# Will this change to a Trainium2 kernel pass its check?

The kernel runs 3 model parts in a row (internvit, dcn, santa) on the 8 cores of one Trainium2 chip. It is written with Tile and Bass and kept as a source tree under src/, which a build step joins into one file. The check builds it, runs it in the instruction-level simulator with the race detector on, and compares the outputs with a reference. The source before the change passes.

## The change

~~~diff
--- a/src/common/norms.py
+++ b/src/common/norms.py
@@ -1,4 +1,4 @@
-from src.common.kinds import ACT, ALU
+from src.common.kinds import ACT, ALU, repeat
 from src.common.tables import LN_EXP
 def row_stats(nc, stats, x, parts, mv=None, width=512):
     for j in parts:
@@ -12,4 +12,35 @@
     nc.scalar.activation(out, scratch, ACT.Exp, scale=-0.5)
 def center_scale(nc, out, x, mean, inv):
     nc.vector.tensor_scalar(out, x, mean, inv, ALU.subtract, ALU.mult)
+class ColumnNorm:
+    def __init__(self, env, x, ps, inv, center, square, eps, group=8):
+        self.env, self.nc, self.x, self.ps, self.inv, self.eps = env, env.nc, x, ps, inv, eps
+        self.center, self.square = center, square
+        self.chunks = x.shape[1]
+        self.groups = [slice(g, g + group) for g in range(0, self.chunks, group)]
+        self.weights = env.consts.mean[self.chunks * 128][:]
+    def _mean(self, i, x, chunks):
+        for c in range(chunks.start, chunks.stop):
+            last = self.nc.tensor.matmul(self.ps[:, i, :], self.weights, x[:, c, :], start=c == 0, stop=c == self.chunks - 1)
+        return last
+    def mean(self):
+        return [self._mean(0, self.x, g) for g in self.groups][-1]
+    def squares(self, engine="act"):
+        for g in self.groups:
+            mean, c, sq = repeat(self.ps[:, 0, :], 1, g.stop - g.start), self.center[:, g, :], self.square[:, g, :]
+            self.nc.vector.tensor_sub(c, self.x[:, g, :], mean)
+            if engine == "act":
+                self.nc.scalar.activation(sq, c, ACT.Square)
+            else:
+                self.nc.vector.tensor_mul(sq, c, c)
+    def variance(self):
+        for g in self.groups:
+            self._mean(1, self.square, g)
+        rstd(self.env, self.inv[:, 0, :], self.ps[:, 1, :], self.eps, self.inv[:, 1, :])
+    def gain(self, gain):
+        for g in self.groups:
+            self.nc.vector.tensor_mul(self.center[:, g, :], self.center[:, g, :], gain[:, g, :])
+    def scale(self, out, tokens=slice(None)):
+        inv = repeat(self.inv[:, 0, tokens], 1, self.chunks)
+        self.nc.vector.tensor_mul(out, self.center[:, :, tokens], inv)
 
--- a/src/internvit/back.py
+++ b/src/internvit/back.py
@@ -1,40 +1,33 @@
 from src.common import warm
+from src.common.exchange import pieces
+from src.common.tables import LN_EXP
 from src.internvit import finish, mlp
+from src.internvit.config import CHUNKS
 from src.internvit.front import Project
 def send_part(env, half):
     env.exchange.scatter(env.sb[f"iv_recv{half}"][:], env.sb[f"iv_part{half}"][:].rearrange("p s n t -> p s (n t)"))
 def first_half(env):
     banks = env.banks.ids("iv_mlp")
     second, up = Project(env, 1, env.banks.ring("iv_second")), mlp.Up(env, 0, banks)
+    first, second_piece = pieces(CHUNKS)
     for m in range(4):
-        up.multiply(m, 0)
-    up.multiply(0, 1)
-    up.spread(banks[4:6])
-    up.norm(0)
-    for m in (1, 2, 3):
-        up.multiply(m, 1)
-        up.norm(m)
+        up.multiply(m, first)
     second.project(0)
     second.project(1)
-    second.x1()
-    env.stream.enter("iv_down0", depth=8, after=["iv_xgall1"], upto="sa_wup_7")
-    mlp.down(env, 0, banks[5:] + banks[:3], range(0, 4))
-    second.mean()
-    mlp.down(env, 0, (banks[3], banks[5]), range(4, 6))
-    second.variance()
-    mlp.down(env, 0, banks[:2], range(6, 8), ("dve", "dve"))
+    up.multiply(0, second_piece)
+    second.center()
+    up.multiply(1, second_piece)
+    second.send()
+    for m in range(4):
+        if m > 1:
+            up.multiply(m, second_piece)
+        up.gelu(m)
+    mlp.down(env, 0, banks[5:] + banks[:5])
     send_part(env, 0)
-    second.keep()
 def second_half(env):
     banks = env.banks.ids("iv_mlp")
-    up = mlp.Up(env, 1, banks[1:])
-    up.multiply(0)
-    up.multiply(1)
-    up.spread((banks[5], banks[0]))
-    up.multiply(2)
-    up.multiply(3)
-    for m in range(4):
-        up.norm(m)
+    mlp.up(env, 1, banks[1:])
+    env.tables.use(LN_EXP)
     finish.scale(env, 0, finish.total(env, 0, env.banks.ring("iv_small")))
     for piece in (0, 1):
         env.exchange.gather_piece(env.sb["dcn_xT"][:], env.sb["iv_yT0"][:], piece)
--- a/src/internvit/finish.py
+++ b/src/internvit/finish.py
@@ -8,5 +8,5 @@
     accumulate(env.nc, ps[:].rearrange("p c t -> p (c t)"), pairs)
     return ps
 def scale(env, half, ps):
-    add_scaled(env, env.vectors.cols("internvit_ls_m"), ps, env.sb[f"iv_xbb{half}"], env.sb[f"iv_yT{half}"], range(CHUNKS))
+    add_scaled(env, "internvit_ls_m", ps, env.sb[f"iv_xbb{half}"], env.sb[f"iv_yT{half}"], range(CHUNKS))
 
--- a/src/internvit/fold.py
+++ b/src/internvit/fold.py
@@ -1,15 +1,11 @@
-from src.common.kinds import ALU
 from src.common.matmul import accumulate
 from src.internvit.config import CHUNKS
-def columns(env):
-    for i, name in enumerate(("g_m", "b_m")):
-        env.nc.vector.tensor_copy(env.sb["iv_gb"][:, :, i], env.vectors.cols(f"internvit_{name}"))
-def coefficients(env, ring):
-    nc, coef = env.nc, env.sb["iv_coef"]
-    ps = ring.next([128, 4, 2])
+def bias_column(env):
+    env.nc.vector.tensor_copy(env.sb["iv_bm"][:], env.vectors.cols("internvit_b_m"))
+def bias(env, ring):
+    nc, sb, vec = env.nc, env.sb, env.vectors
+    ps = ring.next([128, 4])
     for m in range(4):
-        cols = slice(m * 128, (m + 1) * 128)
-        accumulate(nc, ps[:, m, :], [(env.stream.chunk("iv_wup", c)[:, cols], env.sb["iv_gb"][:, c, :]) for c in range(CHUNKS)])
-    nc.vector.tensor_scalar(coef[:, :, 0], ps[:, :, 0], -1.0, None, ALU.mult)
-    nc.vector.tensor_add(coef[:, :, 1], ps[:, :, 1], env.vectors.cols("internvit_b_up"))
+        accumulate(nc, ps[:, m : m + 1], [(env.stream.chunk("iv_wup", c)[:, m * 128 : (m + 1) * 128], sb["iv_bm"][:, c : c + 1]) for c in range(CHUNKS)])
+    nc.vector.tensor_add(sb["iv_bup"][:], ps[:], vec.cols("internvit_b_up"))
 
--- a/src/internvit/front.py
+++ b/src/internvit/front.py
@@ -5,19 +5,21 @@
     def __init__(self, env, half, ring):
         self.env, self.half, self.ring, self.ps = env, half, ring, []
     def project(self, part):
+        self.ps.append(self.ring.next([128, 4, 64]))
+        proj.project(self.env, self.half, self.ps[part], part)
+    def center(self):
+        self.norm = proj.Norm(self.env, self.half, self.ring)
+        self.norm.center()
+    def send(self):
         sb, half = self.env.sb, self.half
-        self.ps.append(self.ring.next([128, 4, 64]))
-        proj.project(self.env, half, self.ps[part], part)
-        self.env.exchange.gather_piece(sb[f"iv_xgall{half}"][:], sb[f"iv_xg{half}"][:], part)
-    def x1(self):
-        proj.keep(self.env, self.half, self.ps, "xb", "x1")
-    def mean(self):
-        self.statistics = proj.Statistics(self.env, self.half, self.ring)
-        self.statistics.mean()
-    def variance(self):
-        self.statistics.variance()
-    def keep(self):
-        proj.keep(self.env, self.half, self.ps, "xbb", "xbb")
+        full, mine = sb[f"iv_h2all{half}"][:], sb[f"iv_h2{half}"][:]
+        self.norm.scale()
+        if half == 0:
+            for piece in (0, 1):
+                self.env.exchange.gather_piece(full, mine, piece)
+        else:
+            self.env.exchange.gather(full, mine, "R p c t -> S p R c t")
+        proj.keep(self.env, half, self.ps)
 def vectors(env, ring):
     for page in (0, 1):
         env.vectors.turn(page, ring)
@@ -67,23 +69,21 @@
     sb = env.sb
     env.exchange.scatter(sb[f"iv_mixr{half}"][:], sb["iv_mixT"][:, half])
     if half == 0:
-        env.stream.enter("iv_attend0", depth=8, after=["iv_mixr0"], upto="dcn_wd3_2")
+        env.stream.enter("iv_attend0", depth=8, after=["iv_mixr0"], upto="dcn_wd3_7")
     else:
-        env.stream.enter("iv_up0", depth=8, after=["iv_mixr1"], upto="sa_wup_4")
-def load_behind_first(env):
-    env.stream.enter("iv_attend0", depth=8, after=["iv_xgall0"], upto="dcn_wd3_5")
+        env.stream.enter("iv_up0", depth=8, after=["iv_h2all0", "iv_mixr1"], upto="sa_wup_7")
 def attention(env, units, steps, folds):
     first = Project(env, 0, units)
     steps |= {
         6: [lambda: vectors(env, units)],
-        7: [lambda: proj.scaled_biases(env), lambda: fold.columns(env)],
+        7: [lambda: proj.scaled_biases(env), lambda: fold.bias_column(env)],
         17: [lambda: send_mix(env, 0)],
         20: [lambda: proj.residual(env, 0, units)],
         22: [lambda: first.project(0)],
-        23: [lambda: first.project(1), first.x1, lambda: load_behind_first(env)],
-        25: [first.mean],
-        27: [first.variance],
-        28: [first.keep, lambda: proj.residual(env, 1, units)],
+        23: [lambda: first.project(1)],
+        25: [first.center],
+        27: [first.send],
+        28: [lambda: proj.residual(env, 1, units)],
     }
     for k in range(TICKS):
         units.tick(k)
@@ -91,8 +91,9 @@
             step()
     units.finish()
     send_mix(env, 1)
-    fold.coefficients(env, units)
-    warm.keep(env, env.banks.ids("iv_warm")[0], 5, env.sb["iv_mixT"][:, 0])
+    warm.keep(env, env.banks.ids("iv_warm")[0], 6, env.sb["iv_mixT"][:, 0])
+    fold.bias(env, units)
+    warm.keep(env, env.banks.ids("iv_warm")[0], 13, env.sb["iv_mixT"][:, 0])
     for step in folds:
         step()
 
--- a/src/internvit/mlp.py
+++ b/src/internvit/mlp.py
@@ -1,8 +1,5 @@
 from src.common import evac
-from src.common.kinds import ALU
-from src.common.exchange import pieces
 from src.common.pipeline import Group
-from src.common.spread import spread
 from src.internvit.config import CHUNKS
 ALL = slice(None)
 def weights(env, name):
@@ -11,31 +8,30 @@
     def __init__(self, env, half, banks):
         self.env, self.half = env, half
         self.ps = [env.banks.take(b, [128, 512]) for b in banks[:4]]
-    def multiply(self, m, part=None):
-        xg, cols = self.env.sb[f"iv_xgall{self.half}"], slice(m * 128, (m + 1) * 128)
-        for c in range(CHUNKS) if part is None else pieces(CHUNKS)[part]:
-            lhsT = self.env.stream.chunk("iv_wup", c)[:, cols]
-            self.env.nc.tensor.matmul(self.ps[m][:], lhsT, xg[:, :, c, :], start=c == 0, stop=c == CHUNKS - 1)
-    def spread(self, banks):
-        env = self.env
-        for k, (name, bank) in enumerate(zip(("iv_mean", "iv_inv_m"), banks)):
-            ps = env.banks.take(bank, [128, 8, 64])
-            spread(env, ps[:], env.sb[f"iv_stats{self.half}"][:, :, k, :])
-            env.nc.scalar.copy(env.sb[name][:], ps[:].rearrange("p r t -> p (r t)"))
-    def norm(self, m):
-        sb, pre = self.env.sb, self.env.sb[f"iv_pre{m % 2}"][:]
-        self.env.nc.vector.scalar_tensor_tensor(pre, sb["iv_mean"][:], sb["iv_coef"][:, m, 0:1], self.ps[m][:], ALU.mult, ALU.add)
-        self.env.nc.vector.tensor_mul(pre, pre, sb["iv_inv_m"][:])
-        evac.gelu(self.env, sb[f"iv_hid{self.half}_{m}"][:], pre, sb["iv_coef"][:, m, 1:2])
-def down(env, half, banks, chunks=range(CHUNKS), engines=("dve", "act")):
+    def multiply(self, m, chunks=range(CHUNKS)):
+        h2 = self.env.sb[f"iv_h2all{self.half}"]
+        for c in chunks:
+            lhsT = self.env.stream.chunk("iv_wup", c)[:, m * 128 : (m + 1) * 128]
+            self.env.nc.tensor.matmul(self.ps[m][:], lhsT, h2[:, :, c, :], start=c == 0, stop=c == CHUNKS - 1)
+    def gelu(self, m):
+        evac.gelu(self.env, self.env.sb[f"iv_hid{self.half}_{m}"][:], self.ps[m][:], self.env.sb["iv_bup"][:, m : m + 1])
+def up(env, half, banks):
+    sb = env.sb
+    h2, groups = sb[f"iv_h2all{half}"], []
+    for m in range(4):
+        pairs = [(env.stream.chunk("iv_wup", c)[:, m * 128 : (m + 1) * 128], h2[:, :, c, :]) for c in range(CHUNKS)]
+        out, bias = sb[f"iv_hid{half}_{m}"][:], sb["iv_bup"][:, m : m + 1]
+        groups.append(Group([128, 512], [(ALL, pairs)], "act", lambda ps, out=out, bias=bias: evac.gelu(env, out, ps, bias), out))
+    env.pipeline.run(f"iv_up{half}", groups, banks, weights(env, "iv_wup") + [h2[:]], [sb["iv_bup"][:]])
+def down(env, half, banks):
     nc, sb = env.nc, env.sb
     part, groups = sb[f"iv_part{half}"], []
     hid = [sb[f"iv_hid{half}_{k}"][:] for k in range(4)]
-    for n in chunks:
+    for n in range(CHUNKS):
         pairs = [(env.stream.chunk("iv_wdown", k)[:, n * 128 : (n + 1) * 128], hid[k]) for k in range(4)]
-        engine, out = engines[n % 2], part[:, :, n, :]
+        engine, out = "act" if n % 2 else "dve", part[:, :, n, :]
         def empty(ps, engine=engine, out=out):
             return evac.copy(nc, engine, out, ps.rearrange("p (s t) -> p s t", t=64))
         groups.append(Group([128, 512], [(ALL, pairs)], engine, empty, part[:]))
-    env.pipeline.run(f"iv_down{half}_{chunks.start}", groups, banks, weights(env, "iv_wdown") + hid)
+    env.pipeline.run(f"iv_down{half}", groups, banks, weights(env, "iv_wdown") + hid)
 
--- a/src/internvit/plan.py
+++ b/src/internvit/plan.py
@@ -34,13 +34,8 @@
         Buf("iv_own", [64, 2, 1024], BF16, "load", "iv_proj0"),
         Buf("iv_lsb_a", [128, 8], F32, "load", "iv_proj1"),
         Buf("iv_lsb_m", [128, 8], F32, "load", "iv_proj1"),
-        Buf("iv_lsg", [128, 8], F32, "load", "iv_up0"),
-        Buf("iv_gb", [128, 8, 2], BF16, "iv_attend0", "iv_proj1"),
-        Buf("iv_coef", [128, 4, 2], F32, "iv_proj0", "iv_up1"),
-        Buf("iv_mean", [128, 512], F32, "iv_up0", "iv_up1"),
-        Buf("iv_inv_m", [128, 512], F32, "iv_up0", "iv_up1"),
-        Buf("iv_pre0", [128, 512], F32, "iv_up0", "iv_up1"),
-        Buf("iv_pre1", [128, 512], F32, "iv_up0", "iv_up1"),
+        Buf("iv_bm", [128, 8], BF16, "iv_attend0", "iv_proj1"),
+        Buf("iv_bup", [128, 4], F32, "iv_norm", "iv_up1"),
     ]
     out += [Buf("iv_inv", [128, 2, 512], F32, "iv_attend0", "iv_proj0")]
     out += [Buf(f"iv_pt{i}", [128, 512], BF16, "iv_values", "iv_proj0") for i in range(4)]
@@ -57,15 +52,12 @@
     out += halves("iv_mixr", [128, 8, 64], BF16, ("iv_values", "iv_values"), ("iv_proj0", "iv_up0"))
     out += halves("iv_xb", [128, 8, 64], F32, ("iv_attend0", "iv_attend0"), normed)
     out += halves("iv_xbb", [128, 8, 64], F32, ("iv_attend0", "iv_attend0"), ("iv_finish0", "dcn_first"))
-    out += halves("iv_xbg", [128, 8, 64], F32, ("iv_attend0", "iv_attend0"), ("iv_proj0", "iv_up0"))
     out += halves("iv_x1", [128, 8, 64], BF16, proj, normed)
     out += halves("iv_c", [128, 8, 64], BF16, proj, normed)
     out += halves("iv_sq", [128, 8, 64], BF16, proj, normed)
-    out += halves("iv_row", [2, 3, 64], F32, proj, normed)
-    out += halves("iv_parts", [2, 2, 2, 64], BF16, proj, down)
-    out += halves("iv_stats", [2, 8, 2, 64], BF16, ("iv_values", "iv_proj1"), up)
-    out += halves("iv_xg", [128, 8, 64], BF16, proj, down)
-    out += halves("iv_xgall", [128, 8, 8, 64], BF16, ("iv_values", "iv_proj1"), up)
+    out += halves("iv_inv_m", [128, 2, 64], F32, proj, normed)
+    out += halves("iv_h2", [128, 8, 64], BF16, proj, down)
+    out += halves("iv_h2all", [128, 8, 8, 64], BF16, ("iv_values", "iv_proj1"), up)
     for m in range(4):
         out += [Buf(f"iv_hid{b}_{m}", [128, 512], BF16, up[b], down[b]) for b in (0, 1)]
     out += halves("iv_part", [128, 8, 8, 64], BF16, down, ("iv_up1", "dcn_deep2"))
--- a/src/internvit/proj.py
+++ b/src/internvit/proj.py
@@ -1,7 +1,6 @@
 from src.common.kinds import ALU, BF16, repeat
 from src.common.matmul import accumulate
-from src.common.norms import rstd
-from src.common.spread import PARTS, split
+from src.common.norms import ColumnNorm
 from src.common.tokens import OWN
 from src.common.transpose import turn
 from src.internvit.config import CHUNKS, EPS
@@ -9,46 +8,36 @@
     nc, sb, vec = env.nc, env.sb, env.vectors
     nc.vector.tensor_mul(sb["iv_lsb_a"][:], vec.cols("internvit_ls_a"), vec.cols("internvit_b_o"))
     nc.vector.tensor_mul(sb["iv_lsb_m"][:], vec.cols("internvit_ls_m"), vec.cols("internvit_b_down"))
-    nc.vector.tensor_mul(sb["iv_lsg"][:], vec.cols("internvit_ls_a"), vec.cols("internvit_g_m"))
 def residual(env, half, ring):
     nc, sb = env.nc, env.sb
     ps = ring.next([128, CHUNKS, OWN], BF16)
     for c in range(CHUNKS):
         turn(env, ps[:, c, :], sb["iv_own"][:, half, c * 128 : (c + 1) * 128])
-    xb = sb[f"iv_xb{half}"][:]
-    nc.vector.tensor_add(xb, ps[:], repeat(sb["iv_lsb_a"][:], 2, OWN))
-    nc.vector.tensor_mul(sb[f"iv_xbg{half}"][:], xb, env.vectors.spread("internvit_g_m", OWN))
-    nc.vector.tensor_add(sb[f"iv_xbb{half}"][:], xb, repeat(sb["iv_lsb_m"][:], 2, OWN))
+    nc.vector.tensor_add(sb[f"iv_xb{half}"][:], ps[:], repeat(sb["iv_lsb_a"][:], 2, OWN))
+    nc.vector.tensor_add(sb[f"iv_xbb{half}"][:], sb[f"iv_xb{half}"][:], repeat(sb["iv_lsb_m"][:], 2, OWN))
 def project(env, half, ps, part):
     chunks = range(part * CHUNKS // 2, (part + 1) * CHUNKS // 2)
     for m in chunks:
         pairs = [(env.stream.chunk("iv_wo", r)[:, m * 128 : (m + 1) * 128], env.sb[f"iv_mixr{half}"][:, r, :]) for r in range(8)]
         accumulate(env.nc, ps[:, m - chunks.start, :], pairs)
-    add_scaled(env, env.sb["iv_lsg"][:], ps, env.sb[f"iv_xbg{half}"], env.sb[f"iv_xg{half}"], chunks)
-def keep(env, half, parts, x, out):
-    n = CHUNKS // 2
+    add_scaled(env, "internvit_ls_a", ps, env.sb[f"iv_xb{half}"], env.sb[f"iv_x1{half}"], chunks)
+def keep(env, half, parts):
+    xbb, n = env.sb[f"iv_xbb{half}"], CHUNKS // 2
     for i, ps in enumerate(parts):
-        add_scaled(env, env.vectors.cols("internvit_ls_a"), ps, env.sb[f"iv_{x}{half}"], env.sb[f"iv_{out}{half}"], range(i * n, (i + 1) * n))
+        add_scaled(env, "internvit_ls_a", ps, xbb, xbb, range(i * n, (i + 1) * n))
 def add_scaled(env, gain, ps, x, out, chunks):
     for i, m in enumerate(chunks):
-        env.nc.vector.scalar_tensor_tensor(out[:, m, :], ps[:, i, :], gain[:, m : m + 1], x[:, m, :], ALU.mult, ALU.add)
-class Statistics:
+        env.nc.vector.scalar_tensor_tensor(out[:, m, :], ps[:, i, :], env.vectors.col(gain, m), x[:, m, :], ALU.mult, ALU.add)
+class Norm:
     def __init__(self, env, half, ring):
-        self.env, self.half, self.ps = env, half, ring.next([128, 2, OWN])
-        self.x1, self.c, self.sq, self.row, self.parts = (env.sb[f"iv_{n}{half}"][:] for n in ("x1", "c", "sq", "row", "parts"))
-        self.weights = env.consts.mean[CHUNKS * 128][:]
-    def _mean(self, i, x):
-        for c in range(CHUNKS):
-            self.env.nc.tensor.matmul(self.ps[:, i, :], self.weights, x[:, c, :], start=c == 0, stop=c == CHUNKS - 1)
-    def mean(self):
-        self._mean(0, self.x1)
-        self.env.nc.vector.tensor_sub(self.c, self.x1, repeat(self.ps[:, 0, :], 1, CHUNKS))
-        self.env.nc.vector.tensor_mul(self.sq, self.c, self.c)
-    def variance(self):
-        env, sb, half = self.env, self.env.sb, self.half
-        self._mean(1, self.sq)
-        env.nc.scalar.copy(self.row[:, 0], self.ps[0:PARTS, 0, :])
-        rstd(env, self.row[:, 1], self.ps[0:PARTS, 1, :], EPS, self.row[:, 2])
-        split(env, self.parts[:, 0], self.row[:, 0:2], self.parts[:, 1])
-        env.exchange.gather(sb[f"iv_stats{half}"][:], self.parts[:, 0], "R p k t -> S p R k t")
+        x1, c, sq, inv, self.h2 = (env.sb[f"iv_{n}{half}"][:] for n in ("x1", "c", "sq", "inv_m", "h2"))
+        self.columns = ColumnNorm(env, x1, ring.next([128, 2, OWN]), inv, c, sq, EPS)
+        self.gain = env.vectors.spread("internvit_g_m", OWN)
+    def center(self):
+        self.columns.mean()
+        self.columns.squares("dve")
+    def scale(self):
+        self.columns.variance()
+        self.columns.gain(self.gain)
+        self.columns.scale(self.h2)
 
--- a/src/santa/flow.py
+++ b/src/santa/flow.py
@@ -6,10 +6,10 @@
 from src.santa.config import MINE, OTHERS
 def tokens(env, y0, dcn, deep):
     halves = [(slice(4 * g, 4 * g + 4), ps) for g, ps in enumerate(deep)]
-    for chunks, ps in halves:
+    for piece, (chunks, ps) in enumerate(halves):
         dcn.join(MINE, chunks, ps)
-    norm.gain(env)
-    env.exchange.gather(env.sb["sa_hall"][:], env.sb["sa_x"][:], "R p c t -> S p R c t")
+        norm.gain(env, chunks)
+        env.exchange.gather_piece(env.sb["sa_hall"][:], env.sb["sa_x"][:], piece)
     env.stream.enter("sa_norm", depth=8, after=["sa_hall"])
     statistics = norm.Statistics(env, env.banks.ring("sa_small"))
     y0.turn()
--- a/src/santa/mlp.py
+++ b/src/santa/mlp.py
@@ -1,6 +1,6 @@
 from src.common import evac
+from src.common.exchange import pieces
 from src.common.kinds import ALU
-from src.common.matmul import accumulate
 from src.common.pipeline import Group
 from src.santa.config import HALF, PAIR, SENT
 ALL = slice(None)
@@ -9,7 +9,7 @@
     def __init__(self, env, m):
         sb, self.env, self.nc, self.m = env.sb, env, env.nc, m
         hall, cols = sb["sa_hall"], slice(m * 128, (m + 1) * 128)
-        self.pairs = [(env.stream.chunk("sa_wup", HALF * h + c)[:, cols], hall[:, h::2, c, :]) for h in (0, 1) for c in range(HALF)]
+        self.pairs = [[(env.stream.chunk("sa_wup", HALF * h + c)[:, cols], hall[:, h::2, c, :]) for h in (0, 1) for c in piece] for piece in pieces(HALF)]
         self.out, self.pre, self.coef = sb[f"sa_hid_{m}"][:], sb[f"sa_pre_{m}"][:], sb["sa_coef"][:, m]
     def coefs(self, ps):
         b_up = self.env.vectors.col("santa_b_up", self.m)
@@ -25,15 +25,18 @@
     def __init__(self, env, banks):
         self.units = [Unit(env, m) for m in range(len(banks))]
         self.ps = [env.banks.take(b, Unit.shape) for b in banks]
-        for unit, ps in zip(self.units, self.ps):
-            accumulate(env.nc, ps[:], unit.pairs)
+        for piece in (0, 1):
+            for unit, ps in zip(self.units, self.ps):
+                last = len(unit.pairs[piece]) - 1
+                for i, (lhsT, rhs) in enumerate(unit.pairs[piece]):
+                    env.nc.tensor.matmul(ps[:], lhsT, rhs, start=piece == i == 0, stop=piece == 1 and i == last)
     def finish(self):
         for unit, ps in zip(self.units, self.ps):
             for step in (unit.coefs, unit.center, unit.scale, unit.gelu):
                 step(ps[:])
 def up(env, banks, units):
     sb, units = env.sb, [Unit(env, m) for m in units]
-    groups = [Group(u.shape, [(ALL, u.pairs)], "act", u.gelu, u.out, (u.coefs, u.center, u.scale), [u.pre]) for u in units]
+    groups = [Group(u.shape, [(ALL, u.pairs[0] + u.pairs[1])], "act", u.gelu, u.out, (u.coefs, u.center, u.scale), [u.pre]) for u in units]
     vectors = [env.vectors.page("santa_b_up"), sb["sa_total"][:], sb["sa_inv"][:]]
     weights = [sb[f"sa_wup_{c}"][:] for c in range(2 * HALF)]
     env.pipeline.run("sa_up", groups, banks, weights + [sb["sa_hall"][:]], [sb["sa_coef"][:]], vectors)
--- a/src/santa/norm.py
+++ b/src/santa/norm.py
@@ -8,10 +8,10 @@
 def prepare(env):
     for i, name in enumerate(("g_m", "b_m")):
         env.nc.vector.tensor_copy(env.sb["sa_x"][:, :, PAIR + i], env.vectors.cols(f"santa_{name}"))
-def gain(env):
-    g = repeat(repeat(env.vectors.cols("santa_g_m"), 2, 2), 3, OWN)
-    out = env.sb["sa_x"][:, :, 0:PAIR].rearrange("p m (s t) -> p m s t", s=2)
-    env.nc.vector.tensor_mul(out, tokens(env), g)
+def gain(env, chunks):
+    g = repeat(repeat(env.vectors.cols("santa_g_m")[:, chunks], 2, 2), 3, OWN)
+    out = env.sb["sa_x"][:, chunks, 0:PAIR].rearrange("p m (s t) -> p m s t", s=2)
+    env.nc.vector.tensor_mul(out, tokens(env, chunks), g)
 class Statistics:
     def __init__(self, env, ring):
         self.env, self.nc, self.sb = env, env.nc, env.sb
--- a/src/schedule.py
+++ b/src/schedule.py
@@ -52,16 +52,16 @@
 def layers(env):
     sb, meet = env.sb, env.exchange.open
     units, steps = front.keys_and_values(env)
-    with meet([sb[n][:] for n in ("iv_mixr0", "iv_xgall0", "iv_stats0", "iv_mixr1")], 5, "first"):
+    with meet([sb[n][:] for n in ("iv_mixr0", "iv_h2all0", "iv_mixr1")], 4, "first"):
         folds = [lambda: dcn_first.fold(env, "dcn_wd1"), lambda: dcn_first.fold(env, "dcn_wc0"), lambda: dcn_first.bias_plus_one(env)]
         front.attention(env, units, steps, folds)
-    with meet([sb[n][:] for n in ("iv_xgall1", "iv_stats1", "iv_recv0")], 4, "second"):
+    with meet([sb[n][:] for n in ("iv_h2all1", "iv_recv0")], 2, "second"):
         back.first_half(env)
     with meet([sb[n][:] for n in ("dcn_xT", "iv_recv1", "dcn_hid1r", "dcn_x1r")], 5, "third"):
         back.second_half(env)
         y0 = dcn_flow.columns(env)
     env.order.mark("third left", env.exchange.left)
-    with meet([sb[n][:] for n in ("dcn_hid2s", "dcn_statsr", "sa_hall", "sa_statsr")] + [results.FAR["y0_1"](env)], 5, "fourth"):
+    with meet([sb[n][:] for n in ("dcn_hid2s", "dcn_statsr", "sa_hall", "sa_statsr")] + [results.FAR["y0_1"](env)], 6, "fourth"):
         spread = sa_flow.tokens(env, y0, *dcn_flow.tokens(env))
     with meet([sb[n][:] for n in ("sa_recv0", "sa_recv1")] + [results.FAR[n](env) for n in ("y1", "y2")], 5, "fifth"):
         sa_flow.perceptron(env, spread)
~~~

## Review

The diff gathers iv_h2all1 whole where iv_xgall1 went in two pieces, gathers sa_hall in pieces where it went whole, and changes the counts given to exchange.open (5 to 4, 4 to 2, 5 to 6). Where are gather_piece, gather, scatter, pieces and open defined, and which lines of src/ use them?

~~~text
$ grep -rnE 'gather_piece|\.gather\(|\.scatter\(|def gather|def scatter|def pieces|def open|exchange\.|\.left|meet\(' src
src/internvit/proj.py:53:        env.exchange.gather(sb[f"iv_stats{half}"][:], self.parts[:, 0], "R p k t -> S p R k t")
src/internvit/front.py:11:        self.env.exchange.gather_piece(sb[f"iv_xgall{half}"][:], sb[f"iv_xg{half}"][:], part)
src/internvit/front.py:68:    env.exchange.scatter(sb[f"iv_mixr{half}"][:], sb["iv_mixT"][:, half])
src/internvit/scores.py:42:    def gather_values(self, tick):
src/internvit/back.py:5:    env.exchange.scatter(env.sb[f"iv_recv{half}"][:], env.sb[f"iv_part{half}"][:].rearrange("p s n t -> p s (n t)"))
src/internvit/back.py:40:        env.exchange.gather_piece(env.sb["dcn_xT"][:], env.sb["iv_yT0"][:], piece)
src/schedule.py:53:    sb, meet = env.sb, env.exchange.open
src/schedule.py:55:    with meet([sb[n][:] for n in ("iv_mixr0", "iv_xgall0", "iv_stats0", "iv_mixr1")], 5, "first"):
src/schedule.py:58:    with meet([sb[n][:] for n in ("iv_xgall1", "iv_stats1", "iv_recv0")], 4, "second"):
src/schedule.py:60:    with meet([sb[n][:] for n in ("dcn_xT", "iv_recv1", "dcn_hid1r", "dcn_x1r")], 5, "third"):
src/schedule.py:63:    env.order.mark("third left", env.exchange.left)
src/schedule.py:64:    with meet([sb[n][:] for n in ("dcn_hid2s", "dcn_statsr", "sa_hall", "sa_statsr")] + [results.FAR["y0_1"](env)], 5, "fourth"):
src/schedule.py:66:    with meet([sb[n][:] for n in ("sa_recv0", "sa_recv1")] + [results.FAR[n](env) for n in ("y1", "y2")], 5, "fifth"):
src/dcn/norm.py:48:        self.env.exchange.swap(sb["dcn_statsr"][:], stats[:])
src/dcn/flow.py:17:        env.exchange.scatter(sb[f"dcn_{name}r"][:], sb[f"dcn_{name}"][:])
src/dcn/rest.py:18:    env.exchange.swap(env.sb["dcn_hid2s"][:], hid2, slots=True)
src/common/rows.py:25:    def pieces(self, env, rank):
src/common/exchange.py:4:def pieces(chunks):
src/common/exchange.py:8:        self.tc, self.cc, self.left = tc, None, None
src/common/exchange.py:10:    def open(self, landing, transfers, stream):
src/common/exchange.py:20:        self.left = self.cc.wait_inc(self.cc.sems[0], inc, acquire_for_writing=new, block_collective=True)
src/common/exchange.py:29:    def gather(self, out, mine, pattern="R p f -> S p R f"):
src/common/exchange.py:31:    def gather_piece(self, out, mine, piece):
src/common/exchange.py:34:        self.gather(out[:, :, chunks, :], mine[:, chunks, :], "R p c t -> S p R c t")
src/common/exchange.py:35:    def scatter(self, out, mine, pattern="R p S f -> S p R f"):
src/results.py:32:    env.exchange.send_to_zero(lambda rank: rows.pieces(env, rank), rows.far(env))
src/santa/norm.py:34:        self.env.exchange.gather(self.sb["sa_statsr"][:], self.sb["sa_stats"][:], "R p k t -> S p R k t")
src/santa/flow.py:12:    env.exchange.gather(env.sb["sa_hall"][:], env.sb["sa_x"][:], "R p c t -> S p R c t")
src/santa/flow.py:45:        env.exchange.scatter(sb[f"sa_recv{half}"][:], sb[f"sa_part{half}"][:].rearrange("p s n t -> p s (n t)"))
~~~

The grep placed pieces, open, gather, gather_piece and scatter in src/common/exchange.py lines 4 to 35, with open taking landing, transfers and stream, and a wait_inc on sems[0] at line 20. How does open turn the transfer count and the list of landing tiles into semaphore counts, and how does gather_piece count its transfers?

~~~text
$ cat -n src/common/exchange.py | sed -n '1,60p'
1	from contextlib import contextmanager
2	from src.common.rank import CORES, GROUP
3	from src.common.routes import Route, arms
4	def pieces(chunks):
5	    return range(chunks // 2), range(chunks // 2, chunks)
6	class Exchange:
7	    def __init__(self, tc):
8	        self.tc, self.cc, self.left = tc, None, None
9	    @contextmanager
10	    def open(self, landing, transfers, stream):
11	        with self.tc.collective(replica_groups=GROUP, shared_outs=landing, sems=transfers + 1, stream=stream) as self.cc:
12	            self.used, self.sources, self.counted = 0, [], 0
13	            yield
14	            assert self.used == transfers, (self.used, transfers)
15	            if len(self.sources) > self.counted:
16	                self.leave()
17	    def leave(self):
18	        new, self.counted = self.sources[self.counted :], len(self.sources)
19	        inc = len(new) * self.tc.nc.gpsimd.remote_dma_broadcast_local_sem_inc
20	        self.left = self.cc.wait_inc(self.cc.sems[0], inc, acquire_for_writing=new, block_collective=True)
21	    def next_sem(self):
22	        self.used += 1
23	        return self.cc.sems[self.used]
24	    def _broadcast(self, out, mine, **form):
25	        sem = self.next_sem()
26	        inc = self.cc.remote_dma_broadcast_einops(out, mine, remote_sem=sem, local_sem=self.cc.sems[0], **form)
27	        self.sources.append(mine)
28	        self.cc.wait_inc(sem, inc, acquire=[out])
29	    def gather(self, out, mine, pattern="R p f -> S p R f"):
30	        self._broadcast(out, mine, repeat=pattern)
31	    def gather_piece(self, out, mine, piece):
32	        at = pieces(mine.shape[1])[piece]
33	        chunks = slice(at.start, at.stop)
34	        self.gather(out[:, :, chunks, :], mine[:, chunks, :], "R p c t -> S p R c t")
35	    def scatter(self, out, mine, pattern="R p S f -> S p R f"):
36	        self._broadcast(out, mine, rearrange=pattern)
37	    def swap(self, landing, mine, slots=False):
38	        sem = self.next_sem()
39	        for arm, rank in arms(self.tc):
40	            to, out = Route(arm, rank ^ 1), landing[:, rank % 2, :] if slots else landing
41	            self.cc.remote_dma(out, mine, remote_sem=sem, pid=to.pid, routing_id=to.routing_id, dma_engine_mask=to.engines)
42	            self.cc.wait_inc(sem, Route(arm, rank, rank ^ 1).engines.bit_count(), acquire=[landing])
43	    def send_to_zero(self, pieces, whole):
44	        sem = self.next_sem()
45	        for arm, rank in arms(self.tc):
46	            to = Route(arm, 0)
47	            for out, mine in pieces(rank):
48	                self.cc.remote_dma(out, mine, remote_sem=sem, pid=to.pid, routing_id=to.routing_id, dma_engine_mask=to.engines)
49	            if rank == 0:
50	                arrivals = [Route(arm, 0, sender).engines.bit_count() * len(list(pieces(sender))) for sender in range(CORES)]
51	                self.cc.wait_inc(sem, sum(arrivals), acquire=[whole])
~~~

Exchange.open gives each transfer its own semaphore, asserts used equals transfers, and each broadcast waits with acquire on its own output; the issues on printed lines give 1+2+1=4 for first and 1+1=2 for second. The diff also alters stream.enter bounds (dcn_wd3_7, sa_wup_7, iv_down0 dropped). What do after, depth and upto make the stream wait for, and which tiles does it fill?

~~~text
$ cat -n src/common/stream.py | sed -n '1,70p'
1	from collections import Counter
2	from src.common.arena import Buf
3	from src.common.kinds import BF16
4	RING = 8
5	class Weight:
6	    def __init__(self, name, w, need, last, per=1, early="load", folded=None):
7	        self.name, self.w, self.per = name, w, per
8	        self.k, self.n = w.shape
9	        self.early, self.need, self.last, self.folded = early, need, last, folded
10	    def buffers(self):
11	        n, shape, whole = self.k // 128 // self.per, [128, self.per, self.n], (self.last, self.need)
12	        ends = [(self.folded, self.folded) if self.folded and 2 * i >= n else whole for i in range(n)]
13	        return [Buf(f"{self.name}_{i}", shape, BF16, None, *ends[i], self.early) for i in range(n)]
14	    def loads(self):
15	        rows = 128 * self.per
16	        for i in range(self.k // rows):
17	            yield f"{self.name}_{i}", self.w[i * rows : (i + 1) * rows, :].rearrange("(c p) n -> p c n", p=128)
18	class Stream:
19	    def __init__(self, env):
20	        self.env = env
21	        self.sems = [env.tc.alloc_semaphore(f"stream{i}") for i in range(RING)]
22	        self.turn = 0
23	        self.waiting, self.per = [], {}
24	    def add(self, first, weights):
25	        self.per = {w.name: w.per for w in weights}
26	        self.waiting = first + [load for w in weights for load in w.loads()]
27	    def chunk(self, name, c):
28	        per = self.per[name]
29	        return self.env.sb[f"{name}_{c // per}"][:, c % per, :]
30	    def enter(self, stage, depth=1, behind=None, after=(), upto=None):
31	        plan, names = self.env.sb.plan, [name for name, _ in self.waiting]
32	        n = next((i for i, name in enumerate(names) if name == upto or plan.at[plan.born[name]] > plan.at[stage]), len(names))
33	        now, self.waiting = self.waiting[:n], self.waiting[n:]
34	        if now:
35	            self.issue([(self.env.sb[name][:], src) for name, src in now], depth, behind, [self.env.sb[n][:] for n in after], f"stream_{now[0][0]}")
36	    def issue(self, loads, depth, behind, after, name):
37	        nc, counts, flying, done = self.env.nc, Counter(), [], {}
38	        with self.env.tc.tile_critical(name=name, done=done) as section:
39	            if behind:
40	                self.env.order.hold(section, behind)
41	            if after:
42	                nc.sync.keepalive_nop([nc.sync.lower_ap(ap) for ap in after])
43	            for out, src in loads:
44	                if len(flying) >= depth:
45	                    nc.sync.wait_ge(*flying[-depth])
46	                sem = self.sems[self.turn % RING]
47	                self.turn += 1
48	                counts[sem.num] += 16
49	                flying.append((sem, counts[sem.num]))
50	                nc.sync.dma_start(out=out, in_=src).then_inc(sem, 16)
51	                done[flying[-1]] = [out, *after]
52	                after = []
~~~

Stream.enter loads from the waiting list until the upto name or until a tile whose birth lies after the stage; issue reads the after tiles with one keepalive_nop on the sync engine, then starts the DMAs. The birth comes from plan.born. Which lifetimes does src/internvit/plan.py give, and does a stage iv_norm (iv_bup, in the diff) exist there?

~~~text
$ cat -n src/internvit/plan.py | sed -n '1,76p'
1	from src.common.arena import Buf
2	from src.common.kinds import BF16, F32
3	BANKS = {
4	    "iv_warm": (0,),
5	    "iv_turned": (4, 5, 6, 7),
6	    "iv_qkv": (2, 3),
7	    "iv_early_scores": (0, 1),
8	    "iv_scores": (0, 1, 2, 3),
9	    "iv_shifted": (4, 5),
10	    "iv_mixed": (6, 7),
11	    "iv_mlp": (0, 1, 2, 3, 4, 5),
12	    "iv_small": (6, 7),
13	    "iv_second": (6, 7, 4),
14	    "y0_0": (6, 4, 0, 1),
15	    "y0_1": (7,),
16	}
17	def halves(name, shape, dtype, first, last):
18	    return [Buf(f"{name}{b}", shape, dtype, first[b], last[b]) for b in (0, 1)]
19	def buffers():
20	    out = [
21	        Buf("iv_h", [128, 4, 1024], BF16, "iv_norm", "iv_norm"),
22	        Buf("iv_stats", [128, 8, 2, 6], F32, "iv_norm", "iv_norm"),
23	        Buf("iv_mv", [128, 8, 2], F32, "iv_norm", "iv_norm"),
24	        Buf("iv_rstd", [128, 8, 2], F32, "iv_norm", "iv_norm"),
25	        Buf("iv_hT", [128, 8, 1024], BF16, "iv_norm", "iv_values"),
26	        Buf("iv_wq", [128, 8, 128], BF16, "load", "iv_norm"),
27	        Buf("iv_wk", [128, 8, 128], BF16, "load", "iv_norm"),
28	        Buf("iv_wv", [128, 8, 128], BF16, "load", "iv_values"),
29	        Buf("iv_rows", [128, 128], BF16, "load", "iv_values"),
30	        Buf("iv_early_raw", [128, 16], BF16, "load", "iv_norm"),
31	        Buf("iv_early", [128, 16], F32, "load", "iv_norm"),
32	        Buf("iv_v", [128, 8, 256], BF16, "load", "iv_proj0"),
33	        Buf("iv_mixT", [128, 2, 8, 64], BF16, "iv_attend0", "iv_down0"),
34	        Buf("iv_own", [64, 2, 1024], BF16, "load", "iv_proj0"),
35	        Buf("iv_lsb_a", [128, 8], F32, "load", "iv_proj1"),
36	        Buf("iv_lsb_m", [128, 8], F32, "load", "iv_proj1"),
37	        Buf("iv_lsg", [128, 8], F32, "load", "iv_up0"),
38	        Buf("iv_gb", [128, 8, 2], BF16, "iv_attend0", "iv_proj1"),
39	        Buf("iv_coef", [128, 4, 2], F32, "iv_proj0", "iv_up1"),
40	        Buf("iv_mean", [128, 512], F32, "iv_up0", "iv_up1"),
41	        Buf("iv_inv_m", [128, 512], F32, "iv_up0", "iv_up1"),
42	        Buf("iv_pre0", [128, 512], F32, "iv_up0", "iv_up1"),
43	        Buf("iv_pre1", [128, 512], F32, "iv_up0", "iv_up1"),
44	    ]
45	    out += [Buf("iv_inv", [128, 2, 512], F32, "iv_attend0", "iv_proj0")]
46	    out += [Buf(f"iv_pt{i}", [128, 512], BF16, "iv_values", "iv_proj0") for i in range(4)]
47	    out += [Buf(f"iv_tops{u}", [128, 4, 2], F32, "load", "iv_proj0") for u in range(4)]
48	    out += [Buf(f"iv_x{t}", [128, 1024], BF16, "load", "iv_norm") for t in range(8)]
49	    for h in (0, 1):
50	        out += [
51	            Buf(f"iv_q{h}", [128, 1024], BF16, "load", "iv_proj0"),
52	            Buf(f"iv_k{h}", [128, 1024], BF16, "load", "iv_proj0"),
53	            Buf(f"iv_max{h}", [128, 4, 65], BF16, "load", "iv_proj0"),
54	        ]
55	    proj, up, down, finish = (("iv_proj0", "iv_proj1"), ("iv_up0", "iv_up1"), ("iv_down0", "iv_down1"), ("iv_finish0", "dcn_first"))
56	    normed = ("iv_proj0", "iv_down0")
57	    out += halves("iv_mixr", [128, 8, 64], BF16, ("iv_values", "iv_values"), ("iv_proj0", "iv_up0"))
58	    out += halves("iv_xb", [128, 8, 64], F32, ("iv_attend0", "iv_attend0"), normed)
59	    out += halves("iv_xbb", [128, 8, 64], F32, ("iv_attend0", "iv_attend0"), ("iv_finish0", "dcn_first"))
60	    out += halves("iv_xbg", [128, 8, 64], F32, ("iv_attend0", "iv_attend0"), ("iv_proj0", "iv_up0"))
61	    out += halves("iv_x1", [128, 8, 64], BF16, proj, normed)
62	    out += halves("iv_c", [128, 8, 64], BF16, proj, normed)
63	    out += halves("iv_sq", [128, 8, 64], BF16, proj, normed)
64	    out += halves("iv_row", [2, 3, 64], F32, proj, normed)
65	    out += halves("iv_parts", [2, 2, 2, 64], BF16, proj, down)
66	    out += halves("iv_stats", [2, 8, 2, 64], BF16, ("iv_values", "iv_proj1"), up)
67	    out += halves("iv_xg", [128, 8, 64], BF16, proj, down)
68	    out += halves("iv_xgall", [128, 8, 8, 64], BF16, ("iv_values", "iv_proj1"), up)
69	    for m in range(4):
70	        out += [Buf(f"iv_hid{b}_{m}", [128, 512], BF16, up[b], down[b]) for b in (0, 1)]
71	    out += halves("iv_part", [128, 8, 8, 64], BF16, down, ("iv_up1", "dcn_deep2"))
72	    out += halves("iv_recv", [128, 8, 512], BF16, ("iv_proj1", "iv_up1"), finish)
73	    out += [Buf("iv_yT0", [128, 8, 64], BF16, "iv_finish0", "dcn_deep2"), Buf("iv_yT1", [128, 8, 64], BF16, "dcn_first", "dcn_cross1")]
74	    return out
~~~

The plan does show iv_norm as a stage, and its iv_mlp and iv_second banks overlap only in bank 4. The new iv_down0 and iv_up1 runs hand banks and tiles to env.pipeline.run. How does src/common/pipeline.py, imported by src/internvit/mlp.py, order its engines, its banks and the tiles that each group reads and writes?

~~~text
$ cat -n src/common/pipeline.py | sed -n '1,75p'
1	class Group:
2	    def __init__(self, shape, parts, engine, evacuate, out, cook=None, cooked=()):
3	        self.shape, self.parts, self.engine, self.evacuate, self.out = shape, parts, engine, evacuate, out
4	        self.cook, self.cooked = cook, cooked
5	class Pipeline:
6	    def __init__(self, env):
7	        self.env = env
8	        self.made = env.tc.alloc_semaphore("groups_made")
9	        self.cooked = env.tc.alloc_semaphore("groups_cooked")
10	        self.empty = {e: env.tc.alloc_semaphore(f"groups_emptied_{e}") for e in ("act", "dve")}
11	    def run(self, name, groups, banks, reads, act_reads=(), dve_reads=()):
12	        nc, made, empty, done = self.env.nc, self.made, self.empty, {}
13	        engines = {"act": nc.scalar, "dve": nc.vector}
14	        counts, last, cooked = {"act": 0, "dve": 0}, [], 0
15	        tiles = [self.env.banks.take(b, groups[0].shape) for b in banks[: len(groups)]]
16	        with self.env.tc.tile_critical(name=name, done=done):
17	            for i, g in enumerate(groups):
18	                ps = tiles[i % len(tiles)]
19	                if i >= len(tiles):
20	                    nc.tensor.wait_ge(*last[i - len(tiles)])
21	                mixed = len({str(view) for view, _ in g.parts}) < len(g.parts)
22	                for n, (view, pairs) in enumerate(g.parts):
23	                    for j, (lhsT, rhs) in enumerate(pairs):
24	                        start = j == 0 and not (mixed and n)
25	                        mm = nc.tensor.matmul(ps[view], lhsT, rhs, start=start, stop=j == len(pairs) - 1, skip_group_check=mixed)
26	                mm.then_inc(made, 1)
27	                engines["dve" if g.cook else g.engine].wait_ge(made, i + 1)
28	                counts[g.engine] += 1
29	                if g.cook:
30	                    counts["dve"] += 1
31	                    cooked += 2
32	                    start, off, end = g.cook
33	                    start(ps[:]).then_inc(self.cooked, 1)
34	                    nc.vector.wait_ge(self.cooked, cooked - 1)
35	                    off(ps[:]).then_inc(empty["dve"], 1)
36	                    nc.vector.wait_ge(empty["dve"], counts["dve"])
37	                    end(ps[:]).then_inc(self.cooked, 1)
38	                    nc.scalar.wait_ge(self.cooked, cooked)
39	                    last.append((empty["dve"], counts["dve"]))
40	                else:
41	                    last.append((empty[g.engine], counts[g.engine]))
42	                g.evacuate(ps[:]).then_inc(empty[g.engine], 1)
43	                done.setdefault((empty[g.engine], counts[g.engine]), []).extend([g.out, *g.cooked])
44	            done.setdefault((made, len(groups)), []).extend(reads)
45	            if cooked:
46	                done.setdefault((self.cooked, cooked), []).extend(dve_reads)
47	            for i, t in enumerate(tiles):
48	                done.setdefault(last[range(i, len(groups), len(tiles))[-1]], []).append(t[:])
49	            done.get((empty["act"], counts["act"]), []).extend(act_reads)
~~~

Each pipeline section takes its banks before it starts, and matmuls wait on the emptied count of the group that last used the bank, so iv_down0 on six banks works if those tiles are freed. Stream births remain open. Where are the weights declared, the stages listed, and the stream entered?

~~~text
$ grep -rnE 'Weight\(|stream\.enter\(|STAGES|"iv_proj1", "|"iv_proj0",$|def (take|ring|next|col|cols|spread|gelu|use|hold|mark|tokens|keep)\(' src
src/internvit/proj.py:28:def keep(env, half, parts, x, out):
src/internvit/norm_in.py:48:    def spread(self):
src/internvit/mlp.py:19:    def spread(self, banks):
src/internvit/front.py:19:    def keep(self):
src/internvit/front.py:70:        env.stream.enter("iv_attend0", depth=8, after=["iv_mixr0"], upto="dcn_wd3_2")
src/internvit/front.py:72:        env.stream.enter("iv_up0", depth=8, after=["iv_mixr1"], upto="sa_wup_4")
src/internvit/front.py:74:    env.stream.enter("iv_attend0", depth=8, after=["iv_xgall0"], upto="dcn_wd3_5")
src/internvit/plan.py:72:    out += halves("iv_recv", [128, 8, 512], BF16, ("iv_proj1", "iv_up1"), finish)
src/internvit/weights.py:11:        Weight("iv_wo", ins["internvit_w_o"], "iv_proj0", "iv_up0"),
src/internvit/weights.py:12:        Weight("iv_wup", ins["internvit_w_up"], "iv_up0", "iv_up1", per=2),
src/internvit/weights.py:13:        Weight("iv_wdown", ins["internvit_w_down"], "iv_down0", "iv_down1"),
src/internvit/scores.py:57:    def next(self, shape, dtype=F32):
src/internvit/back.py:20:    env.stream.enter("iv_down0", depth=8, after=["iv_xgall1"], upto="sa_wup_7")
src/schedule.py:22:STAGES = ["load", "iv_norm", "iv_values", "iv_attend0", "iv_proj0", "iv_proj1", "iv_up0", "iv_down0"]
src/schedule.py:23:STAGES += ["iv_up1", "iv_finish0", "iv_down1", "dcn_first", "dcn_deep2", "dcn_cross1", "dcn_deep3", "dcn_join"]
src/schedule.py:24:STAGES += ["sa_norm", "sa_up", "sa_down", "sa_finish"]
src/schedule.py:30:        bufs = consts.buffers(STAGES[0], STAGES[-1]) + vectors.buffers(STAGES[0], STAGES[-1])
src/schedule.py:33:        env = Env(tc, ins, outs, Arena(pool, STAGES, bufs), Banks(psum, iv_plan.BANKS, dcn_plan.BANKS, sa_plan.BANKS))
src/schedule.py:41:    env.stream.enter("load", depth=8, upto="dcn_wc1_15")
src/dcn/flow.py:24:def tokens(env):
src/dcn/flow.py:26:    env.stream.enter("dcn_deep2", depth=8, behind="third left", upto="sa_wdown_3")
src/dcn/weights.py:4:    first = [Weight(f"dcn_w{n}", ins[f"dcn_w_{n}"], "dcn_first", "dcn_first", per=4, folded="iv_proj1") for n in FIRST]
src/dcn/weights.py:5:    return first + [Weight(f"dcn_w{n}", ins[f"dcn_w_{n}"], stage, stage, per) for n, stage, per in REST]
src/common/warm.py:1:def keep(env, bank, times, moving):
src/common/spread.py:6:def spread(env, out, parts):
src/common/banks.py:9:    def take(self, bank, shape, dtype=F32):
src/common/banks.py:18:    def ring(self, use):
src/common/banks.py:23:    def next(self, shape, dtype=F32):
src/common/tables.py:6:    def use(self, name):
src/common/order.py:6:    def mark(self, name, inst):
src/common/order.py:8:    def hold(self, inst, name):
src/common/evac.py:15:def gelu(env, out, ps, bias):
src/common/vectors.py:26:    def cols(self, name):
src/common/vectors.py:31:    def col(self, name, c=0):
src/common/vectors.py:33:    def spread(self, name, width):
src/santa/norm.py:6:def tokens(env, chunks=slice(None)):
src/santa/norm.py:43:    def spread(self, ring):
src/santa/flow.py:7:def tokens(env, y0, dcn, deep):
src/santa/flow.py:13:    env.stream.enter("sa_norm", depth=8, after=["sa_hall"])
src/santa/mlp.py:22:    def gelu(self, ps):
(42 lines in all)
~~~

Lines 22 to 24 of src/schedule.py order the stages, with iv_proj1 before iv_up0, and line 6 of src/santa/norm.py shows that tokens accepts chunks. src/internvit/weights.py and src/dcn/weights.py declare weights, those of dcn's FIRST with folded at iv_proj1. How does Arena, in the src/common/arena.py that plan.py imports, choose births and offsets?

~~~text
$ cat -n src/common/arena.py | sed -n '1,75p'
1	import random
2	from src.common.kinds import size_of
3	ALIGN = 64
4	SMALL = 2048
5	PROLOGUE = 3
6	LIMIT = 207 * 1024
7	class Buf:
8	    def __init__(self, name, shape, dtype, first, last, need=None, early=None):
9	        self.name, self.shape, self.dtype, self.first, self.last = name, list(shape), dtype, first, last
10	        self.need, self.early = need, early
11	    def bytes(self):
12	        n = size_of(self.dtype)
13	        for d in self.shape[1:]:
14	            n *= d
15	        return -(-n // ALIGN) * ALIGN
16	class Plan:
17	    def __init__(self, bufs, stages, seed):
18	        self.at = {s: i for i, s in enumerate(stages)}
19	        self.stages = stages
20	        self.placed, self.offset, self.born = [], {}, {}
21	        fixed, rng = [b for b in bufs if b.first is not None], random.Random(seed)
22	        rng.shuffle(fixed)
23	        weight = {b.name: b.bytes() * rng.uniform(1, 8) for b in fixed}
24	        fixed.sort(key=lambda b: (self.at[b.last] < PROLOGUE, -weight[b.name]))
25	        fits = all(self.put(b, self.at[b.first]) for b in fixed)
26	        born, self.lateness = 0, 0 if fits else float("inf")
27	        for b in bufs if fits else ():
28	            if b.first is None:
29	                tries = range(max(born, self.at[b.early]), self.at[b.need] + 1)
30	                born = next((s for s in tries if self.put(b, s)), len(stages))
31	                self.lateness += born * b.bytes() if born < len(stages) else float("inf")
32	    def put(self, b, born):
33	        last, n = self.at[b.last], b.bytes()
34	        assert born <= last, b.name
35	        busy = sorted((o, o + m) for o, m, lo, hi in self.placed if lo <= last and born <= hi)
36	        gaps, end = [], 0
37	        for o, e in busy + [(LIMIT, LIMIT)]:
38	            if o - end >= n:
39	                gaps.append((end, o))
40	            end = max(end, e)
41	        if not gaps:
42	            return False
43	        small = n < SMALL and b.first is not None
44	        spot = gaps[-1][1] - n if small else gaps[0][0] if b.first is None else min(gaps, key=lambda g: g[1] - g[0])[0]
45	        self.placed.append((spot, n, born, last))
46	        self.offset[b.name], self.born[b.name] = spot, self.stages[born]
47	        return True
48	def best_plan(bufs, stages, tries=200):
49	    plan = min((Plan(bufs, stages, seed) for seed in range(tries)), key=lambda p: p.lateness)
50	    assert plan.lateness < float("inf"), "arena: no plan fits"
51	    return plan
52	class Arena:
53	    def __init__(self, pool, stages, bufs):
54	        self.pool = pool
55	        self.bufs = {b.name: b for b in bufs}
56	        assert len(self.bufs) == len(bufs), "two buffers of one name"
57	        self.plan = best_plan(bufs, stages)
58	        self.tiles = {}
59	    def __getitem__(self, name):
60	        if name not in self.tiles:
61	            b = self.bufs[name]
62	            self.tiles[name] = self.pool.tile(b.shape, b.dtype, name=name, tag=name, offset=self.plan.offset[name])
63	        return self.tiles[name]
~~~

Plan.put keeps offsets disjoint for overlapping stage ranges, and the diff lowers or keeps the bytes at each stage: iv_bup's 64 replace iv_lsg's 64 before iv_proj0. A tile is made at its first lookup at a fixed offset. iv_bm ends at iv_proj1 but is read after enter("iv_up0"). Which lines in lib/ bear on how the pool.tile of arena.py line 62 treats overlap, release and late reads?

~~~text
$ grep -rnE 'overlap|released|use.after|sems=|def collective|def tile\(|def tile_critical|acquire_for_writing|block_collective' lib/concourse
(library or docs, not printed)
~~~

The lib grep pointed to tile_rust.pyi lines 111, 220 and 849 and open_sends.py line 656 but did not show how overlap or late reads are treated; iv_bm under the iv_up0 stream stays open. The diff of src/internvit/back.py stops at the dcn_xT gather of line 40. Which calls after it use mlp.down's changed signature, bank lists or ACT tables?

~~~text
$ cat -n src/internvit/back.py | sed -n '26,60p'
26	    send_part(env, 0)
27	    second.keep()
28	def second_half(env):
29	    banks = env.banks.ids("iv_mlp")
30	    up = mlp.Up(env, 1, banks[1:])
31	    up.multiply(0)
32	    up.multiply(1)
33	    up.spread((banks[5], banks[0]))
34	    up.multiply(2)
35	    up.multiply(3)
36	    for m in range(4):
37	        up.norm(m)
38	    finish.scale(env, 0, finish.total(env, 0, env.banks.ring("iv_small")))
39	    for piece in (0, 1):
40	        env.exchange.gather_piece(env.sb["dcn_xT"][:], env.sb["iv_yT0"][:], piece)
41	    mlp.down(env, 1, banks)
42	    send_part(env, 1)
43	    warm.keep(env, banks[2], 5, env.sb["iv_hid1_0"][:])
44	def finish_second(env):
45	    finish.scale(env, 1, finish.total(env, 1, env.banks.ring("y0_1")))
~~~

Line 41 of src/internvit/back.py calls mlp.down(env, 1, banks), which fits the new signature, and finish_second goes through finish.scale; those lines show no ACT table. The diff splits norm.gain and the sa_hall gather by chunk after dcn.join(MINE, chunks, ps). Which shapes do sa_x and sa_hall have, and who else writes or reads them or calls join, prepare and OTHERS?

~~~text
$ grep -rnE 'def join|\.join\(|sa_x"|sa_hall"|HALF =|PAIR =|SENT =|OTHERS|prepare\(|def tokens|sa_tok|return env.sb' src
src/internvit/config.py:2:HALF = 512
src/internvit/qkv.py:4:def prepare(env):
src/schedule.py:43:    qkv.prepare(env)
src/schedule.py:64:    with meet([sb[n][:] for n in ("dcn_hid2s", "dcn_statsr", "sa_hall", "sa_statsr")] + [results.FAR["y0_1"](env)], 5, "fourth"):
src/dcn/norm.py:8:    dims = " ".join("abc"[: len(ap.shape) - 2])
src/dcn/norm.py:68:    def join(self, tokens, chunks, deep):
src/dcn/flow.py:24:def tokens(env):
src/dcn/flow.py:32:    santa.prepare(env)
src/dcn/rest.py:4:PAIR = 2 * OWN
src/common/rows.py:24:        return env.sb[f"{self.far.name}_own"][self.at, :]
src/santa/norm.py:6:def tokens(env, chunks=slice(None)):
src/santa/norm.py:8:def prepare(env):
src/santa/norm.py:10:        env.nc.vector.tensor_copy(env.sb["sa_x"][:, :, PAIR + i], env.vectors.cols(f"santa_{name}"))
src/santa/norm.py:13:    out = env.sb["sa_x"][:, :, 0:PAIR].rearrange("p m (s t) -> p m s t", s=2)
src/santa/config.py:3:PAIR = 2 * OWN
src/santa/config.py:4:SENT = PAIR + 2
src/santa/config.py:6:OTHERS = (slice(0, 48, 2), slice(48, 64))
src/santa/config.py:8:HALF = CHUNKS // 2
src/santa/flow.py:6:from src.santa.config import MINE, OTHERS
src/santa/flow.py:7:def tokens(env, y0, dcn, deep):
src/santa/flow.py:10:        dcn.join(MINE, chunks, ps)
src/santa/flow.py:12:    env.exchange.gather(env.sb["sa_hall"][:], env.sb["sa_x"][:], "R p c t -> S p R c t")
src/santa/flow.py:13:    env.stream.enter("sa_norm", depth=8, after=["sa_hall"])
src/santa/flow.py:21:    for others in OTHERS:
src/santa/flow.py:25:    for i, others in enumerate(OTHERS):
src/santa/flow.py:28:            dcn.join(others, chunks, ps)
src/santa/mlp.py:11:        hall, cols = sb["sa_hall"], slice(m * 128, (m + 1) * 128)
src/santa/mlp.py:39:    env.pipeline.run("sa_up", groups, banks, weights + [sb["sa_hall"][:]], [sb["sa_coef"][:]], vectors)
src/santa/plan.py:14:        Buf("sa_x", [128, 8, 50], BF16, "dcn_deep3", "sa_finish"),
src/santa/plan.py:15:        Buf("sa_hall", [128, 8, 8, 50], BF16, "dcn_deep2", "sa_up"),
src/build.py:108:            self.edits.append((n.lineno, n.col_offset, n.end_col_offset, "global " + ", ".join(self.prefix + x for x in n.names)))
src/build.py:145:    def joined(self):
src/build.py:198:    text = "\n".join(out) + "\n"
~~~

sa_x is [128, 8, 50] and deep chunks are 0 to 3 and 4 to 7, so each sa_hall piece is one joined group; dcn/flow.py line 32 calls prepare, and OTHERS are joined later, at santa/flow.py line 28. iv_up1 now calls evac.gelu inside a critical section with then_inc. What does evac.gelu return, and does it load a table inside the section?

~~~text
$ cat -n src/common/evac.py | sed -n '1,40p'
1	from src.common.kinds import ACT, ALU
2	from src.common.tables import GELU
3	def copy(nc, engine, out, ps):
4	    return nc.scalar.copy(out, ps) if engine == "act" else nc.vector.tensor_copy(out, ps)
5	def affine(nc, engine, out, ps, gain, bias):
6	    if engine == "act":
7	        nc.scalar.activation(out, ps, ACT.Identity, bias=bias, scale=gain)
8	    else:
9	        nc.vector.tensor_scalar(out, ps, gain, bias, ALU.mult, ALU.add)
10	def relu(nc, engine, out, ps, bias):
11	    if engine == "act":
12	        nc.scalar.activation(out, ps, ACT.Relu, bias=bias)
13	    else:
14	        nc.vector.tensor_scalar(out, ps, bias, 0.0, ALU.add, ALU.max)
15	def gelu(env, out, ps, bias):
16	    env.tables.use(GELU)
17	    return env.nc.scalar.activation(out, ps, ACT.Gelu_apprx_tanh, bias=bias)
~~~

evac.gelu returns the activation, so then_inc attaches to it, but it first calls tables.use(GELU), whose code those lines do not show. The iv_up0 stream looks tiles up before fold.bias reads iv_bm and before the folds read dcn_wd1, which can end at iv_proj1. The lib grep pointed to tile_rust.pyi line 111: what does tile() say of an offset that overlaps a live tile?

~~~text
$ cat -n lib/concourse/tile_rust.pyi | sed -n '105,184p'
(library or docs, not printed)
~~~

The lines 105 to 184 of tile_rust.pyi give only the signature with offset, so they do not show how a late read of a displaced tile is treated. That hazard stays open for iv_bm and the folded dcn_wd1 weights. Counts, piece slices, banks and return values agree on the lines read. Does the changed kernel pass the check?

## Verdict

1. The change: iv_h2all replaces iv_xgall and iv_stats, the bias fold becomes iv_bup, and sa_hall goes out in two pieces.
2. Semaphores: exchange.py:10-28 gives each transfer its own semaphore and asserts the count. First has 1+2+1=4 (mixr0, two h2all0 pieces, mixr1); second has 1+1=2; fourth gains one piece, 5+1=6. leave multiplies the number of sources, so its total follows. Closed on those lines.
3. Pieces: sa_x is [128, 8, 50] (santa/plan.py:14), so the pieces are chunks 0-3 and 4-7, equal to the joined groups. prepare stands at dcn/flow.py:32; OTHERS join later (santa/flow.py:28).
4. Banks: pipeline.py:15-20 takes banks before the section and waits on the emptied count. iv_down0 shares bank 4 with the second norm and 0 to 3 with Up, all issued earlier. How banks.take frees a tile was not read; this is likely sound.
5. evac.py:15-17 returns the activation for then_inc; tables.use was not read.
6. Memory: arena.py:32-47 separates overlapping stage ranges, and the diff removes more bytes than it adds. The new placement was not computed.
7. The greatest risk, open: enter("iv_up0") looks up weights before fold.bias reads iv_bm and before the folds. The source before the change has the same order; that closes nothing, yet arena.py:43-44 puts small tiles at the top end of the last gap and weights at the lowest gap. Collision is unlikely.
8. Likely outcome: passes.

Forecast: passes.

## The check

~~~text
tile_stack_internvit_dcn_santa.py: 52 modules, 1682 lines
Relative error of output 0 in the simulator: 3.244e-03
Relative error of output 1 in the simulator: 5.148e-03
Relative error of output 2 in the simulator: 5.715e-03
1 passed
~~~

## What the pass rests on

The check printed 1 passed, with relative errors of 3.244e-03, 5.148e-03 and 5.715e-03, so the verdict held; it does not show what the treatment of iv_bm was. The changed iv_down0 runs eight groups on six banks, and lines 19 and 20 of src/common/pipeline.py stand before a bank's second use. Does taking that wait from iv_down0 alone make the check fail?

The diff makes iv_down0 one section of eight groups on six banks, so groups 6 and 7 write the banks of groups 0 and 1 again. Line 20 of src/common/pipeline.py makes the tensor engine wait until the vector or scalar engine has emptied that bank. The made semaphore orders the copy behind its matmuls, but not the next matmuls behind the copy. Without the wait for iv_down0, the matmuls of groups 6 and 7 and the earlier copies are unordered on the same PSUM bytes, likely a data race.

~~~diff
--- a/src/common/pipeline.py
+++ b/src/common/pipeline.py
@@ -16,7 +16,7 @@
         with self.env.tc.tile_critical(name=name, done=done):
             for i, g in enumerate(groups):
                 ps = tiles[i % len(tiles)]
-                if i >= len(tiles):
+                if i >= len(tiles) and name != "iv_down0":
                     nc.tensor.wait_ge(*last[i - len(tiles)])
                 mixed = len({str(view) for view, _ in g.parts}) < len(g.parts)
                 for n, (view, pairs) in enumerate(g.parts):
~~~

The build likely succeeds, and the simulator likely stops with a RaceCondition in iv_down0: a matmul of group 6 or 7 writes a PSUM bank that the copy at evac.py line 4 reads without an order.

~~~text
tile_stack_internvit_dcn_santa.py: 52 modules, 1682 lines
E   concourse.bass_interp.WorkerRaceCondition: Worker process crashed during simulation: 1 (exit code 1), 2 (exit code 1), 3 (exit code 1), 4 (exit code 1), 5 (exit code 1), 6 (exit code 1), 7 (exit code 1), 8 (exit code 1)
E   Worker 1 raised bass_rust.PsumBankConflict: PSUM bank conflict (core 0): PE WRITE(bank5_105_1408) and the earlier DVE READ(bank5_105_1408) both use PSUM bank 5, partitions 0-31, and nothing orders them: the earlier instruction is DVE instruction #144 and engine PE is only synchronized with DVE instructions through #133. Two engines may not access one 2048-byte PSUM bank within the same 32-partition quadrant at the same time, reads included and whether or not their bytes overlap (here partitions 0-127 on DVE and 0-127 on PE): the bank is one single-ported RAM per partition and the hardware does not arbitrate. On trn2 the NEFF runs to completion and NRT reports TRAINIUM_NC_ERROR_TYPE_PSUM_COLLISION (NRT_EXEC_COMPLETED_WITH_ERR, code 1004), a colliding read can return corrupted data and a colliding Activation or DVE write is mostly dropped; measured for every pairing of a PE write, an Activation read or write and a DVE read or write in one block, clean across quadrants and across banks. Order the two with a semaphore wait, or put them on different banks. (neuron-cc's scheduler fence
E   Prior Instruction I-1421 : DVE TensorCopy wait:S[DMAHW5_88]>=16 out=[dt.bfloat16@iv_part0_1407_set:[[4096, 128], [512, 8], [1, 64]]] in=[dt.float32@bank5_105_1408_set:[[512, 128], [1, 512]]]  update:S[groups_emptied_dve]++1 layer=timed_kernel
E   Current Instruction I-1452 :  PE Matmult out=[dt.float32@bank5_105_1408_set:[[512, 128], [1, 512]]] in=[dt.bfloat16@iv_hid0_0_1390_set:[[512, 128], [1, 512]], dt.bfloat16@iv_wdown_0_148_set+768:[[1024, 128], [1, 128]]] start_tensor_calc=True stop_tensor_calc=False tile_size=(128, 128) tile_position=(0, 0)  layer=timed_kernel
E   Prior READ AP: PhysicalAccessPattern(ap=[[512, 128], [1, 512]], offset=0, dtype=dt.float32, dynamic_ap_info=None, memref='bank5_105_1408', memsetref='bank5_105_1408_set', shape_register=None, bass_ap=None)
E   Current WRITE AP: PhysicalAccessPattern(ap=[[512, 128], [1, 512]], offset=0, dtype=dt.float32, dynamic_ap_info=None, memref='bank5_105_1408', memsetref='bank5_105_1408_set', shape_register=None, bass_ap=None)
E   Prior Instruction Traceback:
E     File "test_sim_stack_internvit_dcn_santa.py", line 1161, in test_tile_stack_internvit_dcn_santa
E       _rtest()
E     File "test_sim_stack_internvit_dcn_santa.py", line 867, in test_tile_stack_internvit_dcn_santa
E       _ret = tile_stack_internvit_dcn_santa_kernel(tc, ins, outs)
E     File "src/main.py:17, in tile_stack_internvit_dcn_santa_kernel
E       schedule__run(tc, ins, outs)
E     File "src/schedule.py:37, in schedule__run
E       schedule__layers(env)
E     File "src/schedule.py:59, in schedule__layers
E       internvit_back__first_half(env)
E     File "src/internvit/back.py:25, in internvit_back__first_half
E       internvit_mlp__down(env, 0, banks[5:] + banks[:5])
E     File "src/internvit/mlp.py:36, in internvit_mlp__down
E       env.pipeline.run(f"iv_down{half}", groups, banks, internvit_mlp__weights(env, "iv_wdown") + hid)
E     File "src/common/pipeline.py:42, in run
E       g.evacuate(ps[:]).then_inc(empty[g.engine], 1)
E     File "src/internvit/mlp.py:34, in empty
E       return common_evac__copy(nc, engine, out, ps.rearrange("p (s t) -> p s t", t=64))
E     File "src/common/evac.py:4, in common_evac__copy
E       return nc.scalar.copy(out, ps) if engine == "act" else nc.vector.tensor_copy(out, ps)
E   Current Instruction Traceback:
E     File "test_sim_stack_internvit_dcn_santa.py", line 1161, in test_tile_stack_internvit_dcn_santa
E       _rtest()
E     File "test_sim_stack_internvit_dcn_santa.py", line 867, in test_tile_stack_internvit_dcn_santa
E       _ret = tile_stack_internvit_dcn_santa_kernel(tc, ins, outs)
E     File "src/main.py:17, in tile_stack_internvit_dcn_santa_kernel
E       schedule__run(tc, ins, outs)
E     File "src/schedule.py:37, in schedule__run
E       schedule__layers(env)
E     File "src/schedule.py:59, in schedule__layers
E       internvit_back__first_half(env)
E     File "src/internvit/back.py:25, in internvit_back__first_half
E       internvit_mlp__down(env, 0, banks[5:] + banks[:5])
...
E       env.pipeline.run(f"iv_down{half}", groups, banks, internvit_mlp__weights(env, "iv_wdown") + hid)
E     File "src/common/pipeline.py:25, in run
E       mm = nc.tensor.matmul(ps[view], lhsT, rhs, start=start, stop=j == len(pairs) - 1, skip_group_check=mixed)
E   (The other workers' errors are in this exception's `raised`, and on stderr.)
1 failed
~~~

## Why

The changed kernel passed. In it, iv_down0 is one section of eight groups on six banks, so groups 6 and 7 return to the banks of groups 0 and 1. Line 20 of src/common/pipeline.py makes PE wait on groups_emptied_dve or groups_emptied_act before that return. With the wait skipped for iv_down0 alone, worker 1 raised PsumBankConflict: a PE matmul wrote bank 5 while nothing ordered it after the DVE copy into iv_part0. The runs do not isolate the memory placement, the exchange counts or the late read of iv_bm.

To carry away: in the source before the change and in the changed one, pipeline.run put a wait on an emptied count before a section's matmuls returned to a bank, and skipping it for iv_down0 in the changed one left PE and DVE unordered on bank 5.

Read before the verdict: src/common/exchange.py:1-60, src/common/stream.py:1-70, src/internvit/plan.py:1-76, src/common/pipeline.py:1-75, src/common/arena.py:1-75, src/internvit/back.py:26-60, src/common/evac.py:1-40, lib/concourse/tile_rust.pyi:105-184.
